# Will this change to a Trainium2 kernel pass its check?

The kernel runs 3 model parts in a row (pythia, gemma, granited) on the 8 cores of one Trainium2 chip. It is written with Tile and Bass and kept as a source tree under src/, which a build step joins into one file. The check builds it, runs it in the instruction-level simulator with the race detector on, and compares the outputs with a reference. The source before the change passes.

## The change

~~~diff
--- a/src/common/arena.py
+++ b/src/common/arena.py
@@ -9,7 +9,9 @@
 G = HA + 20 * KB
 RECV = G + 18 * KB
 RING = RECV + 10 * KB
-RING_END = 191 * KB
+G2 = 173 * KB
+RING_END = G2
+END = G2 + 18 * KB
 class Arena:
     def __init__(self, tc, stack):
         self.sbuf = stack.enter_context(tc.sbuf_pool(name="arena", bufs=1))
--- a/src/common/exchange.py
+++ b/src/common/exchange.py
@@ -1,32 +1,28 @@
-from src.common import arena
-from src.common.env import BF16, GROUPS, P
-def gather(env, out, src, pattern, stream=None, **sizes):
-    with env.tc.collective(replica_groups=GROUPS, shared_outs=[out], sems=1, stream=stream) as cc:
-        (recv,) = cc.sems
-        inc = cc.remote_dma_broadcast_einops(out, src, remote_sem=recv, repeat=pattern, sizes=sizes)
-        cc.wait_inc(recv, inc, acquire=[out])
-def scatter(env, out, src, pattern, stream=None, **sizes):
-    with env.tc.collective(replica_groups=GROUPS, shared_outs=[out], sems=1, stream=stream) as cc:
-        (recv,) = cc.sems
-        inc = cc.remote_dma_broadcast_einops(out, src, remote_sem=recv, rearrange=pattern, sizes=sizes)
-        cc.wait_inc(recv, inc, acquire=[out])
-def to_owners(env, part, stream):
-    recv = env.arena.sb("recv", list(part.shape), BF16, arena.RECV)
-    scatter(env, recv[:], part[:], "R (S p) a c -> S (R p) a c", stream)
-    return recv
+from src.common.env import GROUPS
 class Round:
-    def __init__(self, env, stream, outs):
-        self.env, self.outs, self.turn = env, outs, 0
-        self.opened = env.tc.collective(replica_groups=GROUPS, shared_outs=[o[:] for o in outs], sems=len(outs), stream=stream)
-    def __enter__(self):
+    def __init__(self, env, stream, outs, count):
+        self.turn, self.sent = 0, {}
+        self.opened = env.tc.collective(replica_groups=GROUPS, shared_outs=[o[:] for o in outs], sems=count, stream=stream)
         self.cc = self.opened.__enter__()
-        return self
-    def __exit__(self, *what):
-        return self.opened.__exit__(*what)
-    def gather(self, src, pattern):
-        out, sem = self.outs[self.turn], self.cc.sems[self.turn]
+    def close(self):
+        self.opened.__exit__(None, None, None)
+    def _send(self, out, src, **how):
+        sem = self.cc.sems[self.turn]
+        inc = self.cc.remote_dma_broadcast_einops(out, src, remote_sem=sem, **how)
+        self.sent[self.turn] = (sem, inc, out)
         self.turn += 1
-        inc = self.cc.remote_dma_broadcast_einops(out[:], src, remote_sem=sem, repeat=pattern)
-        self.cc.wait_inc(sem, inc, acquire=[out[:]])
-        return out
+        return self.turn - 1
+    def gather(self, out, src, pattern):
+        return self._send(out, src, repeat=pattern)
+    def scatter(self, out, src, pattern):
+        return self._send(out, src, rearrange=pattern)
+    def arrive(self, turn, block=False):
+        sem, inc, out = self.sent.pop(turn)
+        self.cc.wait_inc(sem, inc, acquire=[out], block_collective=block)
+def gather(env, out, src, pattern, stream):
+    one = Round(env, stream, [out], 1)
+    one.arrive(one.gather(out, src, pattern))
+    one.close()
+def to_owners(ex, recv, part):
+    ex.arrive(ex.scatter(recv[:], part[:], "R (S p) a c -> S (R p) a c"))
 
--- a/src/common/order.py
+++ b/src/common/order.py
@@ -5,11 +5,9 @@
     for gen in gens:
         for _ in gen:
             pass
-def weave(main, *fills, after=None):
+def weave(main, *fills):
     for n, _ in enumerate(main):
         for gen, at, every in fills:
             if n >= at and (n - at) % every == 0:
                 step(gen)
-        if after:
-            after(n)
 
--- a/src/common/owner.py
+++ b/src/common/owner.py
@@ -6,6 +6,7 @@
 BF_AT = [at + 2560 for at in KEEP_AT]
 SQ_AT, T_AT, H_AT, R_AT = (arena.X + 7680 + n for n in (0, 1280, 3840, 5120))
 ROWS_AT = [arena.X + 13312, arena.X + 18432]
+LAST_ROWS_AT = [arena.RECV, arena.RECV + 5120]
 def sum_tokens(env, recv):
     tiles = recv.shape[2] // P
     pieces = []
@@ -13,7 +14,7 @@
         ps = env.state["att"].next("own_sum", [P, n, TOKENS])
         for j in range(n):
             for a in range(2):
-                env.stream.mark = env.nc.tensor.matmul(ps[:, j, 16 * a : 16 * a + 16], lhsT=recv[:, a, P * (lo + j) : P * (lo + j + 1)], rhs=env.consts.token[:], start=True, stop=True)
+                env.nc.tensor.matmul(ps[:, j, 16 * a : 16 * a + 16], lhsT=recv[:, a, P * (lo + j) : P * (lo + j + 1)], rhs=env.consts.token[:], start=True, stop=True)
         pieces.append((ps, lo, n))
     return pieces
 def squares(env, pieces, tiles):
@@ -33,9 +34,9 @@
     return r.unsqueeze(1).to_broadcast([P, n, TOKENS])
 def over_tokens(cols, n):
     return cols.unsqueeze(2).to_broadcast([P, n, TOKENS])
-def rows(env, half, y):
+def rows(env, y, at):
     tiles = y.shape[1]
-    out = env.arena.sb("own_rows", [TOKENS, tiles, P], BF16, ROWS_AT[half])
+    out = env.arena.sb("own_rows", [TOKENS, tiles, P], BF16, at)
     for lo in range(0, tiles, 8):
         n = min(8, tiles - lo)
         ps = env.state["tp"].next("own_rows_t", [TOKENS, n, P], BF16)
@@ -44,8 +45,8 @@
         env.nc.vector.tensor_copy(out=out[:, lo : lo + n, :], in_=ps[:])
         yield
     return out
-def publish(env, half, y, dest):
-    mine = yield from rows(env, half, y)
+def publish(env, half, y, dest, at):
+    mine = yield from rows(env, y, at)
     width = y.shape[1] * P
     every = env.nc.dram_tensor(f"all_{dest.name}{half}", [CORES, TOKENS, width], BF16)
     exchange.gather(env, every[:, :, :], mine[:].rearrange("t k p -> t (k p)"), "R t c -> S R t c", "out")
--- a/src/common/stream.py
+++ b/src/common/stream.py
@@ -1,8 +1,6 @@
 from dataclasses import dataclass
-from concourse import mybir
 from src.common import arena
 from src.common.env import BF16, P
-SYNC = mybir.DependencyInfo(mybir.DependencyClass.Sync, mybir.DependencyReason.DATA)
 @dataclass
 class Load:
     name: str
@@ -11,7 +9,7 @@
     width: int
     pieces: object
     inner: int = 1
-    cut: int = 0
+    run: int = 0
 class Weight:
     def __init__(self, load):
         self.load, self.pages = load, []
@@ -24,14 +22,11 @@
         self.env = env
         self.free = [(arena.RING, arena.RING_END)]
         self.queue, self.held = [], {}
-        self.paced = False
-        self.mark = None
     def add(self, loads):
         for load in loads:
             self.held[load.name] = Weight(load)
             self.queue += [(load, lo) for lo in range(0, load.rows, load.per)]
-        if not self.paced:
-            self.pump()
+        self.pump()
     def give(self, base, end):
         merged = []
         for a, b in sorted(self.free + [(base, end)]):
@@ -40,10 +35,8 @@
             else:
                 merged.append((a, b))
         self.free = merged
-    def tick(self, pages=1):
-        self.pump(pages, self.mark)
-    def pump(self, pages=None, after=None):
-        while self.queue and pages != 0:
+    def pump(self):
+        while self.queue:
             load, lo = self.queue[0]
             hi = min(load.rows, lo + load.per)
             shape = [P, hi - lo, load.width]
@@ -52,17 +45,13 @@
             if at is None:
                 return
             self.queue.pop(0)
-            pages = pages and pages - 1
             self.free = [(a + size if a == at else a, b) for a, b in self.free if (a, b) != (at, at + size)]
             tile = self.env.arena.sb(f"w_{load.name}_{lo}", shape, BF16, at)
             self.held[load.name].pages.append((tile, at, size))
-            step = load.cut or hi - lo
-            for k in range(lo, hi, step):
-                for part, src in load.pieces(tile[:, k - lo : min(hi, k + step) - lo], k, min(hi, k + step)):
-                    dma = self.env.nc.sync.dma_start(out=part, in_=src)
-                    if after:
-                        self.env.tc.add_manual_dep(dma.ins, after.ins.name, SYNC, reason="pace")
-                        after = None
+            for part, src in load.pieces(tile[:], lo, hi):
+                run = load.run or part.shape[-1]
+                for n in range(0, part.shape[-1], run):
+                    self.env.nc.sync.dma_start(out=part[..., n : min(n + run, part.shape[-1])], in_=src[..., n : min(n + run, part.shape[-1])])
     def get(self, name):
         w = self.held[name]
         assert len(w.pages) == -(-w.load.rows // w.load.per), (name, len(w.pages), self.queue[:1], self.free)
@@ -71,8 +60,7 @@
         for name in names:
             for _, at, size in self.held.pop(name).pages:
                 self.give(at, at + size)
-        if not self.paced:
-            self.pump()
+        self.pump()
 def rows_of(src):
     return lambda t, lo, hi: [(t, src[:, lo:hi])]
 
--- a/src/gemma/config.py
+++ b/src/gemma/config.py
@@ -1,9 +1,9 @@
-from src.common.arena import G, HA, NT, X
+from src.common.arena import G2, HA, NT, X
 T, D, HD, FF = 512, 2304, 256, 1152
 KT = D // 128
 EPS = 1e-6
 SCALE, CAP = 0.0625, 50.0
-HT_AT = [G, G + 9216]
+RUN = 256
 QKT_AT = HA
 V_AT = HA + 4096
 MIXT_AT = HA + 6144
@@ -14,7 +14,7 @@
 HID_AT = HA
 GELU_AT = [HA + 18432, HA + 19456]
 ROT_RAW_AT = [X + 20 * 1024, X + 21 * 1024]
-PART_AT = [NT, NT + 10240]
+PART_AT = {"gm_part": [NT, NT + 10240], "gm_down": [G2, G2 + 9216]}
 EIGHT = ("core_a", "core_b", "hbm")
 SHARD = {
     "gemma_w_q": (None, EIGHT),
--- a/src/gemma/mlp.py
+++ b/src/gemma/mlp.py
@@ -4,22 +4,22 @@
 CHUNK = 384
 TILES = CHUNK // P
 def o_loads(env):
-    return [Load("gemma_o", 2, 1, c.D, rows_of(env.ins["gemma_w_o"].rearrange("(k p) n -> p k n", p=P)))]
+    return [Load("gemma_o", 2, 1, c.D, rows_of(env.ins["gemma_w_o"].rearrange("(k p) n -> p k n", p=P)), run=c.RUN)]
 def mlp_loads(env):
     def cols(name, s, k, n):
         src = env.ins[name][:, s * n : (s + 1) * n].rearrange("(k p) n -> p k n", p=P)
-        return Load(f"{name}{s}", k, k // 3, n, rows_of(src))
+        return Load(f"{name}{s}", k, k // 3, n, rows_of(src), run=c.RUN if n > CHUNK else 0)
     pairs = [cols(name, s, c.KT, CHUNK) for s in range(c.FF // CHUNK) for name in ("gemma_w_gate", "gemma_w_up")]
     return pairs + [cols("gemma_w_down", s, c.FF // P, 2 * CHUNK) for s in range(c.D // CHUNK // 2)]
 def rows_out(env, half, name, kt, lhs, rhs, done=lambda s: None):
     nc, st = env.nc, env.state
-    part = st["gm"][f"part{half}"] = env.arena.sb(f"{name}{half}", [P, 2, c.D], BF16, c.PART_AT[half])
+    part = st["gm"][f"part{half}"] = env.arena.sb(f"{name}{half}", [P, 2, c.D], BF16, c.PART_AT[name][half])
     for s in range(c.D // CHUNK):
         for a in range(2):
             toks = slice(P * (2 * half + a), P * (2 * half + a) + P)
             acc = st["acc"].next(name, [P, CHUNK])
             for k in range(kt):
-                env.stream.mark = nc.tensor.matmul(acc[:], lhsT=lhs(k, toks), rhs=rhs(k, s), start=k == 0, stop=k == kt - 1)
+                nc.tensor.matmul(acc[:], lhsT=lhs(k, toks), rhs=rhs(k, s), start=k == 0, stop=k == kt - 1)
             copy = nc.scalar.copy if a else nc.vector.tensor_copy
             copy(out=part[:, a, s * CHUNK : (s + 1) * CHUNK], in_=acc[:])
             if a and half:
@@ -42,7 +42,7 @@
         for j, name in enumerate(names):
             w = env.stream.get(name)
             for k in range(c.KT):
-                env.stream.mark = nc.tensor.matmul(acc[:, j], lhsT=w.at(k, slice(m * P, m * P + P)), rhs=toks[:, k], start=k == 0, stop=k == c.KT - 1)
+                nc.tensor.matmul(acc[:, j], lhsT=w.at(k, slice(m * P, m * P + P)), rhs=toks[:, k], start=k == 0, stop=k == c.KT - 1)
             if j == 0:
                 yield
         g = a.sb("gm_gelu", [P, 256], BF16, c.GELU_AT[m % 2])
--- a/src/gemma/owner.py
+++ b/src/gemma/owner.py
@@ -1,7 +1,14 @@
-from src.common import exchange, owner
+from src.common import arena, exchange, owner
 from src.common.env import ALU, BF16, CORES, F32, P
 from src.gemma import config as c
-def spread(env, half, x, gain):
+def open_round(env, name, width, at, stream):
+    gm = env.state["gm"]
+    recv = env.state["recv"] = env.arena.sb("recv", [P, 2, width], BF16, arena.RECV)
+    gm[name] = [env.arena.sb(f"{name}{half}", [P, CORES, c.KT, owner.TOKENS], BF16, at + 9216 * half) for half in range(2)]
+    env.state["ex"] = exchange.Round(env, stream, [recv, *gm[name]], 4)
+def arrive(env, block=False):
+    env.state["ex"].arrive(env.state["gm"].pop("sent"), block)
+def spread(env, x, gain, into):
     nc, a, gm = env.nc, env.arena, env.state["gm"]
     sq = owner.squares(env, [(x, 0, c.KT)], c.KT)
     yield
@@ -10,14 +17,12 @@
     nc.vector.tensor_tensor(out=t[:], in0=x, in1=owner.over_tiles(r, c.KT), op=ALU.mult)
     h = a.sb("own_h", [P, c.KT, owner.TOKENS], BF16, owner.H_AT)
     nc.vector.tensor_tensor(out=h[:], in0=t[:], in1=owner.over_tokens(gm[gain], c.KT), op=ALU.mult)
-    every = a.sb(f"h_t{half}", [P, CORES, c.KT, owner.TOKENS], BF16, c.HT_AT[half])
-    exchange.gather(env, every[:], h[:], "R f k t -> S f R k t", half)
-    return every
+    gm["sent"] = env.state["ex"].gather(into[:], h[:], "R f k t -> S f R k t")
 def add_normed(env, half, x, gain, out):
     nc, gm = env.nc, env.state["gm"]
-    recv = exchange.to_owners(env, gm[f"part{half}"], half)
+    exchange.to_owners(env.state["ex"], env.state["recv"], gm[f"part{half}"])
     yield
-    pieces = owner.sum_tokens(env, recv)
+    pieces = owner.sum_tokens(env, env.state["recv"])
     sq = owner.squares(env, pieces, c.KT)
     yield
     r = owner.token_rstd(env, sq, c.EPS)
@@ -27,13 +32,12 @@
     nc.vector.tensor_tensor(out=t[:], in0=t[:], in1=owner.over_tokens(gm[gain], c.KT), op=ALU.mult)
     nc.vector.tensor_tensor(out=out, in0=x, in1=t[:], op=ALU.add)
 def enter(env, half):
-    gm = env.state["gm"]
-    gm.setdefault("h", {})[half] = yield from spread(env, half, env.state[f"y0{half}"][:, 0 : c.KT], "g_a")
+    yield from spread(env, env.state[f"y0{half}"][:, 0 : c.KT], "g_a", env.state["gm"]["h"][half])
 def middle(env, half):
     gm = env.state["gm"]
     x2 = gm[f"x2{half}"] = env.arena.sb(f"x2{half}", [P, c.KT, owner.TOKENS], F32, owner.KEEP_AT[half])
     yield from add_normed(env, half, env.state[f"y0{half}"][:, 0 : c.KT], "g_a2", x2[:])
-    gm.setdefault("h2", {})[half] = yield from spread(env, half, x2[:], "g_m")
+    yield from spread(env, x2[:], "g_m", gm["h2"][half])
 def leave(env, half):
     y = env.state[f"y1{half}"] = env.arena.sb(f"y1{half}", [P, c.KT, owner.TOKENS], BF16, owner.BF_AT[half])
     yield from add_normed(env, half, env.state["gm"][f"x2{half}"][:], "g_m2", y[:])
--- a/src/gemma/qkv.py
+++ b/src/gemma/qkv.py
@@ -14,7 +14,7 @@
     acc = env.state["acc"].next("gm_qkv", [P, 2, 256])
     for m in range(2):
         for k in range(c.KT):
-            env.stream.mark = nc.tensor.matmul(acc[:, m], lhsT=w.at(k, slice(m * P, m * P + P)), rhs=toks[:, k], start=k == 0, stop=k == c.KT - 1)
+            nc.tensor.matmul(acc[:, m], lhsT=w.at(k, slice(m * P, m * P + P)), rhs=toks[:, k], start=k == 0, stop=k == c.KT - 1)
         yield acc
     if half == 1:
         env.stream.done(name)
--- a/src/granited/config.py
+++ b/src/granited/config.py
@@ -1,15 +1,16 @@
-from src.common.arena import G, HA, NT
+from src.common.arena import G2, HA, NT, X
 LAYERS, B, D, HEADS, HD, PAST, FF = 3, 32, 2048, 4, 64, 256, 512
 KT = D // 128
 OWN = KT // 8
 EPS = 1e-5
 SCALE = 0.125
 RESIDUAL = 0.5
-CUT = 2048
-ENTRY_AT = NT
-ROUND_AT = [NT + 4096, NT + 11264]
-KT_AT = [G, G + 8192]
-SMALL_AT, SMALL_END = HA + 9216, HA + 20480
+RUN = 256
+ENTRY_AT = NT + 16384
+ROUND_AT = [G2, G2 + 7168]
+KT_AT = [HA + 9216, HA]
+X0_AT = HA + 17408
+SMALL_AT, SMALL_END = X + 13312, X + 23552
 EIGHT = ("core_a", "core_b", "hbm")
 SHARD = {
     "granited_w_q": (None, None, EIGHT),
--- a/src/granited/layers.py
+++ b/src/granited/layers.py
@@ -10,17 +10,18 @@
             fill()
             order.step(keys, turns)
         between(layer)
-        with residual.open_round(env, layer) as ex:
-            key, value = attention.queries(env, layer, feats)
-            mix = attention.run(env, layer, key, value)
-            residual.add(env, mlp.attention_out(env, layer, ex, mix, wait), c.RESIDUAL)
-            feats = residual.share(env, ex, (layer, "g_m"))
-            wait(2)
-            residual.add(env, mlp.run(env, layer, ex, feats, lambda: wait(2)), c.RESIDUAL / 2)
-            if layer < last:
-                feats = residual.share(env, ex, (layer + 1, "g_a"))
-                wait()
-            order.finish(keys)
-            if layer == last:
-                residual.store(env, ex)
+        ex = residual.open_round(env, layer)
+        key, value = attention.queries(env, layer, feats)
+        mix = attention.run(env, layer, key, value)
+        residual.add(env, mlp.attention_out(env, layer, ex, mix, wait), c.RESIDUAL)
+        feats = residual.share(env, ex, (layer, "g_m"))
+        wait(2)
+        residual.add(env, mlp.run(env, layer, ex, feats, lambda: wait(2)), c.RESIDUAL / 2)
+        if layer < last:
+            feats = residual.share(env, ex, (layer + 1, "g_a"))
+            wait()
+        order.finish(keys)
+        if layer == last:
+            residual.store(env, ex)
+        ex.close()
 
--- a/src/granited/mlp.py
+++ b/src/granited/mlp.py
@@ -8,10 +8,10 @@
     tiles = CORES * n
     for m in range(c.OWN):
         for k in range(tiles):
-            env.stream.mark = nc.tensor.matmul(acc[:, m, :], lhsT=w.at(k, slice(m * P, m * P + P)), rhs=every[:, k // n, k % n, :], start=k == 0, stop=k == tiles - 1)
+            nc.tensor.matmul(acc[:, m, :], lhsT=w.at(k, slice(m * P, m * P + P)), rhs=every[:, k // n, k % n, :], start=k == 0, stop=k == tiles - 1)
     return acc
 def attention_out(env, layer, ex, mix, fill):
-    every = ex.gather(mix[:], "R f k t -> S f R k t")
+    every = ex.share(mix, "R f k t -> S f R k t")
     fill()
     acc = own_columns(env, "gr_o", weights.get(env, layer, "w_o"), every)
     weights.done(env, layer, "w_o")
@@ -37,7 +37,7 @@
     nc.vector.tensor_tensor(out=u[:], in0=u[:], in1=g[:], op=ALU.mult)
     hid = tile("hid", [P, n, c.B], BF16)
     nc.vector.scalar_tensor_tensor(out=hid[:], in0=t[:], scalar=1.0, in1=u[:], op0=ALU.add, op1=ALU.mult)
-    every = ex.gather(hid[:], "R f k t -> S f R k t")
+    every = ex.share(hid, "R f k t -> S f R k t")
     fill()
     out = own_columns(env, "gr_down", weights.get(env, layer, "w_down"), every)
     weights.done(env, layer, "w_down")
--- a/src/granited/residual.py
+++ b/src/granited/residual.py
@@ -1,5 +1,5 @@
 from concourse import bass
-from src.common import exchange, norm
+from src.common import arena, exchange, norm
 from src.common.env import ACT, ALU, BF16, CORES, F32, P
 from src.granited import config as c
 class Feats:
@@ -9,18 +9,30 @@
     nc, a, st = env.nc, env.arena, env.state["gr"]
     own = st["small"].tile("entry", [P, c.KT, 16], BF16)
     nc.vector.tensor_copy(out=own[:], in_=env.state["y10"][:, 0 : c.KT, 0:16])
-    every = a.sb("gr_entry", [P, CORES, c.KT, 16], BF16, c.ENTRY_AT)
-    exchange.gather(env, every[:], own[:], "R f k t -> S f R k t", "g0")
+    every, ex = env.state["entry"], env.state["ex"]
+    env.state["entry_sent"] = ex.gather(every[:], own[:], "R f k t -> S f R k t")
     yield
-    raw = st["small"].tile("x0", [P, c.KT, 2, 16], BF16)
+    raw = a.sb("gr_x0", [P, c.KT, 2, 16], BF16, c.X0_AT)
     nc.vector.tensor_copy(out=raw[:], in_=every[:, 0:2].rearrange("f r k p -> f k r p"))
-    gained = st["small"].tile("x0g", [P, c.KT, c.B], BF16)
+    gained = a.sb("gr_x0g", [P, c.KT, c.B], BF16, c.X0_AT + 1024)
     flat = raw[:].rearrange("f k r p -> f k (r p)")
     nc.vector.tensor_tensor(out=gained[:], in0=flat, in1=st["cols"][:, 0 : c.KT].unsqueeze(2).to_broadcast([P, c.KT, c.B]), op=ALU.mult)
     from_all = st["x"] = st["small"].tile("x", [P, c.OWN, c.B], F32)
     pid = nc.vector.partition_id()
     nc.vector.tensor_copy(out=from_all[:], in_=flat[:, bass.ds(pid * c.OWN, c.OWN), :])
     st["entry"] = Feats(lambda k: gained[:, k, :], flat)
+class LayerRound(exchange.Round):
+    def __init__(self, env, stream, outs, count):
+        super().__init__(env, stream, outs, count)
+        self.outs = iter(outs)
+    def share(self, src, pattern):
+        out = next(self.outs)
+        self.arrive(self.gather(out[:], src[:], pattern))
+        return out
+def open_entry(env):
+    recv = env.state["recv"] = env.arena.sb("recv", [P, 2, 2304], BF16, arena.RECV)
+    every = env.state["entry"] = env.arena.sb("gr_entry", [P, CORES, c.KT, 16], BF16, c.ENTRY_AT)
+    env.state["ex"] = exchange.Round(env, "c", [recv, every], 3)
 def open_round(env, layer):
     last = layer == c.LAYERS - 1
     shapes = [(2,), (2, c.OWN), (c.FF // P,), (c.OWN,) if last else (2, c.OWN)]
@@ -28,7 +40,7 @@
     for n, shape in enumerate(shapes):
         outs.append(env.arena.sb(f"gr_all{n}", [P, CORES, *shape, c.B], BF16, at))
         at += 2048 if n else 1024
-    return exchange.Round(env, f"g{layer % 2}", outs)
+    return LayerRound(env, f"g{layer % 2}", outs, 4)
 def add(env, acc, scale):
     st = env.state["gr"]
     env.nc.vector.scalar_tensor_tensor(out=st["x"][:], in0=acc[:], scalar=scale, in1=st["x"][:], op0=ALU.mult, op1=ALU.add)
@@ -39,7 +51,7 @@
     for j in range(c.OWN):
         nc.vector.tensor_scalar_mul(out=pay[:, 0, j, :], in0=st["x"][:, j, :], scalar1=st["cols"][:, at + j : at + j + 1])
     nc.scalar.copy(out=pay[:, 1], in_=st["x"][:])
-    every = ex.gather(pay[:], "R f g k t -> S f R g k t")
+    every = ex.share(pay, "R f g k t -> S f R g k t")
     return Feats(lambda k: every[:, k // c.OWN, 0, k % c.OWN, :], every[:, :, 1])
 def squares(env, feats):
     sq = env.state["gr"]["small"].tile("sq", [P, c.KT, c.B], BF16)
@@ -59,7 +71,7 @@
     nc, a, st = env.nc, env.arena, env.state["gr"]
     xb = st["small"].tile("xb", [P, c.OWN, c.B], BF16)
     nc.vector.tensor_copy(out=xb[:], in_=st["x"][:])
-    every = ex.gather(xb[:], "R f k t -> S f R k t")
+    every = ex.share(xb, "R f k t -> S f R k t")
     rows = a.sb("gr_rows", [c.B, c.KT, P], BF16, c.ENTRY_AT)
     for h in range(2):
         ps = env.state["tp"].next("gr_rows_t", [c.B, 8, P], BF16)
--- a/src/granited/weights.py
+++ b/src/granited/weights.py
@@ -7,7 +7,7 @@
     rows = lambda ap: ap.rearrange("(k p) n -> p k n", p=P)
     def one(name, src, per, inner=1):
         _, n, width = src.shape
-        return Load(f"gr{layer}_{name}", n, per, width, rows_of(src), inner=inner, cut=max(1, c.CUT // (2 * width)))
+        return Load(f"gr{layer}_{name}", n, per, width, rows_of(src), inner=inner, run=c.RUN)
     def cache(name):
         return one(name, get(name)[:, 0].rearrange("b (s h) e -> s b (h e)", h=2), 16)
     down = get("w_down").rearrange("(r p m) n -> p r (m n)", p=P, m=4)
--- a/src/pythia/owner.py
+++ b/src/pythia/owner.py
@@ -18,10 +18,11 @@
     x = env.state[f"py_res{half}"] = env.arena.sb(f"xof{half}", [P, c.KT, owner.TOKENS], F32, owner.KEEP_AT[half])
     nc.vector.tensor_tensor(out=x[:], in0=ps[:], in1=owner.over_tokens(env.state["py"]["out_bias"][:], c.KT), op=ALU.add)
 def run(env, half):
+    ex = env.state["ex"]
     x = env.state[f"py_res{half}"]
     y = env.state[f"y0{half}"] = env.arena.sb(f"y0{half}", [P, c.KT, owner.TOKENS], BF16, owner.BF_AT[half])
-    recv = exchange.to_owners(env, env.state[f"py_part{half}"], half)
+    exchange.to_owners(ex, env.state["recv"], env.state[f"py_part{half}"])
     yield
-    for ps, lo, n in owner.sum_tokens(env, recv):
+    for ps, lo, n in owner.sum_tokens(env, env.state["recv"]):
         env.nc.vector.tensor_tensor(out=y[:, lo : lo + n], in0=ps[:], in1=x[:, lo : lo + n], op=ALU.add)
 
--- a/src/schedule.py
+++ b/src/schedule.py
@@ -90,70 +90,65 @@
         for half in range(2):
             yield
             py_owner.residual(env, half)
+    gm_owner.open_round(env, "h", c.D, arena.G, "a")
     weave(py_mlp.out(env, 0), (prepare(), 1, 1))
     own = st["own_chain"] = [chain(py_owner.run(env, half), gm_owner.enter(env, half)) for half in range(2)]
     step(own[0])
-    stream.mark = None
-    def late(n):
-        stream.paced = n >= 8
-    weave(py_mlp.out(env, 1), (own[0], 3, 1), after=late)
+    weave(py_mlp.out(env, 1), (own[0], 3, 1))
 def gemma(env):
     st, stream = env.state, env.stream
     own = st["own_chain"]
     finish(own[0])
+    gm_owner.arrive(env, block=True)
     step(own[1])
-    tick = lambda *at: lambda n: stream.tick() if n in at else None
-    publish = owner.publish(env, 0, st["y00"], env.outs[0])
     gm_qkv.start(env)
-    weave(gm_qkv.run(env, 0), (own[1], 3, 1), after=tick(3, 4))
+    weave(gm_qkv.run(env, 0), (own[1], 3, 1))
     attention = [gm_attention.run(env, half) for half in range(2)]
     gm_qkv.turn_values(env, 0)
     step(attention[0])
     finish(own[1])
-    finish(attention[0])
-    weave(gm_mlp.attention_out(env, 0), (publish, 3, 3))
+    gm_owner.arrive(env)
+    st["ex"].close()
+    gm_owner.open_round(env, "h2", gm_config.D, arena.G2, "b")
+    finish(attention[0], gm_mlp.attention_out(env, 0))
     middle = [gm_owner.middle(env, half) for half in range(2)]
     step(middle[0])
-    weave(gm_qkv.run(env, 1), (middle[0], 3, 1), after=tick(3, 4))
-    finish(publish)
-    publish = owner.publish(env, 1, st["y01"], env.outs[0])
+    weave(gm_qkv.run(env, 1), (middle[0], 3, 1))
+    stream.give(arena.G, arena.RECV)
+    stream.pump()
     gm_qkv.turn_values(env, 1)
     step(attention[1])
     step(middle[0])
     step(attention[1])
-    finish(middle[0], attention[1])
-    weave(gm_mlp.attention_out(env, 1), (publish, 3, 3))
+    finish(middle[0], attention[1], gm_mlp.attention_out(env, 1))
+    gm_owner.arrive(env, block=True)
     step(middle[1])
+    stream.give(arena.NT, gr_config.ENTRY_AT)
+    stream.pump()
     gm_mlp.start(env)
-    weave(gm_mlp.gate_up(env, 0, 0), (middle[1], 3, 1), after=tick(0, 1, 2, 3, 4))
+    weave(gm_mlp.gate_up(env, 0, 0), (middle[1], 3, 1))
     weave(gm_mlp.gate_up(env, 0, 1), (middle[1], 0, 1))
     finish(middle[1])
-    stream.paced = False
-    stream.pump()
+    gm_owner.arrive(env)
+    st["ex"].close()
     gr_tables.fetch(env)
-    for half, s in ((1, 0), (1, 1), (0, 2), (1, 2)):
-        weave(gm_mlp.gate_up(env, half, s), (publish, 2, 2))
-    finish(publish)
+    publish = [owner.publish(env, half, st[f"y0{half}"], env.outs[0], owner.ROWS_AT[half]) for half in range(2)]
+    for n, (half, s) in enumerate(((1, 0), (1, 1), (0, 2), (1, 2))):
+        weave(gm_mlp.gate_up(env, half, s), (publish[n // 2], 2, 2))
+    finish(*publish)
+    gr_residual.open_entry(env)
     gr_tables.build(env)
     finish(gm_mlp.down(env, 0))
     leave = [gm_owner.leave(env, half) for half in range(2)]
     step(leave[0])
     keys = gr_attention.turn_keys(env, 0)
-    def start():
-        yield from leave[0]
-        yield from gr_residual.enter(env)
-    st["gr_start"] = start()
-    weave(gm_mlp.down(env, 1), (st["gr_start"], 4, 2), (keys, 1, 3))
+    start = st["gr_start"] = chain(leave[0], gr_residual.enter(env))
+    weave(gm_mlp.down(env, 1), (start, 4, 2), (keys, 1, 3))
     finish(keys)
-    stream.give(arena.HA, gr_config.SMALL_AT)
-    stream.pump()
+    st["ex"].arrive(st["entry_sent"], block=True)
     step(leave[1])
-    def rest():
-        yield from leave[1]
-        stream.give(arena.RECV, arena.RING)
-        stream.give(*arena.CONSTS["gemma"])
-        stream.pump()
-    st["gm_leave"] = rest()
+    st["gm_leave"] = leave[1]
+    st["ex"].close()
 def granited(env):
     st = env.state
     finish(st["gr_start"])
@@ -161,7 +156,8 @@
     def between(layer):
         if layer == 1:
             finish(st["gm_leave"])
-            out.extend(owner.publish(env, half, st[f"y1{half}"], env.outs[1]) for half in range(2))
+            env.stream.give(*arena.CONSTS["gemma"])
+            out.extend(owner.publish(env, half, st[f"y1{half}"], env.outs[1], owner.LAST_ROWS_AT[half]) for half in range(2))
             for o in out:
                 step(o, 4)
     gr_layers.run(env, lambda: step(st["gm_leave"]), between)
~~~

## Review

The diff moves many tiles to new offsets, adds G2 at 173 KB and shortens the ring. Which steps of the generators stand in what order at the start of src/schedule.py before the change?

~~~text
$ cat -n src/schedule.py | sed -n '1,80p'
1	from contextlib import ExitStack
2	from itertools import chain
3	from src.common import arena, owner
4	from src.common.arena import Arena, Banks
5	from src.common.consts import Consts, fetch_rows, rows_to_columns, split
6	from src.common.env import Env
7	from src.common.order import finish, step, weave
8	from src.common.stream import Stream
9	from src.gemma import attention as gm_attention
10	from src.gemma import config as gm_config
11	from src.gemma import mlp as gm_mlp
12	from src.gemma import owner as gm_owner
13	from src.gemma import qkv as gm_qkv
14	from src.gemma import tables as gm_tables
15	from src.granited import attention as gr_attention
16	from src.granited import config as gr_config
17	from src.granited import layers as gr_layers
18	from src.granited import residual as gr_residual
19	from src.granited import tables as gr_tables
20	from src.granited import weights as gr_weights
21	from src.pythia import attention as py_attention
22	from src.pythia import config as c
23	from src.pythia import front as py_front
24	from src.pythia import mlp as py_mlp
25	from src.pythia import owner as py_owner
26	from src.pythia import qkv as py_qkv
27	def run(tc, ins, outs):
28	    with ExitStack() as stack:
29	        env = Env(tc, ins, outs)
30	        env.arena = Arena(tc, stack)
31	        env.stream = Stream(env)
32	        env.state.update(acc=Banks(env.arena, [0, 1, 2, 3]), tp=Banks(env.arena, [4, 5]), att=Banks(env.arena, [6, 7]))
33	        with tc.manual_schedule():
34	            pythia(env)
35	            gemma(env)
36	            granited(env)
37	def pythia(env):
38	    st, stream = env.state, env.stream
39	    py_front.load_x(env, 0)
40	    py_front.load_x(env, 1)
41	    py_front.load_x(env, 2)
42	    py_front.load_x(env, 3)
43	    stream.add(py_qkv.loads(env))
44	    env.consts = Consts(env)
45	    rows, tables = py_front.fetch_vectors(env), py_qkv.fetch_tables(env)
46	    py_front.start(env)
47	    first, second = py_front.normalize_dve(env, 0), py_front.normalize_act(env, 1)
48	    step(second)
49	    step(first, 5)
50	    step(second)
51	    finish(first, second)
52	    py_front.vectors(env, rows)
53	    py_qkv.tables(env, *tables)
54	    stream.add(py_mlp.up_loads(env) + py_mlp.out_loads(env) + gm_qkv.loads(env) + gm_mlp.o_loads(env) + gm_mlp.mlp_loads(env))
55	    for layer in range(3):
56	        stream.add(gr_weights.loads(env, layer))
57	    py_qkv.start(env)
58	    turn = [py_front.turn(env, 0), py_front.turn(env, 1)]
59	    step(turn[0], 2)
60	    weave(py_qkv.products(env, 0), (turn[0], 0, 1), (py_front.normalize_act(env, 3), 0, 1), (stats := py_front.normalize_dve(env, 2), 0, 1), (stats, 0, 1))
61	    finish(turn[0], stats)
62	    step(turn[1], 2)
63	    evac = [py_qkv.evacuate(env, 0), py_qkv.evacuate(env, 1)]
64	    weave(py_qkv.products(env, 1), (turn[1], 0, 1), (evac[0], 1, 2))
65	    finish(turn[1], evac[0])
66	    py_front.mlp_branch(env)
67	    env.consts.later(env)
68	    gm_tables.fetch(env)
69	    names = ("b_o", "b_down")
70	    biases = fetch_rows(env, "common", "biases", [env.ins[f"pythia_{name}"] for name in names])
71	    gains = fetch_rows(env, "gemma", "gains", [env.ins[f"gemma_{name}"] for name in gm_tables.GAINS])
72	    step(evac[1])
73	    py_attention.start(env)
74	    st["own"] = Banks(env.arena, [2, 3])
75	    acc, st["acc"] = st["acc"], Banks(env.arena, [0, 1])
76	    attention = py_attention.run(env)
77	    def fill():
78	        finish(evac[1])
79	        yield from attention
80	        py_mlp.gelu(env)
~~~

Those lines showed the setup and the start of pythia, not the changed hunk. How do the phases follow in src/schedule.py before the change?

~~~text
$ cat -n src/schedule.py | sed -n '80,155p'
80	        py_mlp.gelu(env)
81	    weave(py_mlp.up(env), (fills := fill(), 0, 1))
82	    finish(fills)
83	    st["acc"] = acc
84	    for half in range(2):
85	        py_owner.fetch_x(env, half)
86	    def prepare():
87	        py_owner.bias(env, split(rows_to_columns(env, "common", "biases", biases), names, c.KT))
88	        yield
89	        yield from gm_tables.build(env, split(rows_to_columns(env, "gemma", "gains", gains), gm_tables.GAINS, gm_config.KT))
90	        for half in range(2):
91	            yield
92	            py_owner.residual(env, half)
93	    weave(py_mlp.out(env, 0), (prepare(), 1, 1))
94	    own = st["own_chain"] = [chain(py_owner.run(env, half), gm_owner.enter(env, half)) for half in range(2)]
95	    step(own[0])
96	    stream.mark = None
97	    def late(n):
98	        stream.paced = n >= 8
99	    weave(py_mlp.out(env, 1), (own[0], 3, 1), after=late)
100	def gemma(env):
101	    st, stream = env.state, env.stream
102	    own = st["own_chain"]
103	    finish(own[0])
104	    step(own[1])
105	    tick = lambda *at: lambda n: stream.tick() if n in at else None
106	    publish = owner.publish(env, 0, st["y00"], env.outs[0])
107	    gm_qkv.start(env)
108	    weave(gm_qkv.run(env, 0), (own[1], 3, 1), after=tick(3, 4))
109	    attention = [gm_attention.run(env, half) for half in range(2)]
110	    gm_qkv.turn_values(env, 0)
111	    step(attention[0])
112	    finish(own[1])
113	    finish(attention[0])
114	    weave(gm_mlp.attention_out(env, 0), (publish, 3, 3))
115	    middle = [gm_owner.middle(env, half) for half in range(2)]
116	    step(middle[0])
117	    weave(gm_qkv.run(env, 1), (middle[0], 3, 1), after=tick(3, 4))
118	    finish(publish)
119	    publish = owner.publish(env, 1, st["y01"], env.outs[0])
120	    gm_qkv.turn_values(env, 1)
121	    step(attention[1])
122	    step(middle[0])
123	    step(attention[1])
124	    finish(middle[0], attention[1])
125	    weave(gm_mlp.attention_out(env, 1), (publish, 3, 3))
126	    step(middle[1])
127	    gm_mlp.start(env)
128	    weave(gm_mlp.gate_up(env, 0, 0), (middle[1], 3, 1), after=tick(0, 1, 2, 3, 4))
129	    weave(gm_mlp.gate_up(env, 0, 1), (middle[1], 0, 1))
130	    finish(middle[1])
131	    stream.paced = False
132	    stream.pump()
133	    gr_tables.fetch(env)
134	    for half, s in ((1, 0), (1, 1), (0, 2), (1, 2)):
135	        weave(gm_mlp.gate_up(env, half, s), (publish, 2, 2))
136	    finish(publish)
137	    gr_tables.build(env)
138	    finish(gm_mlp.down(env, 0))
139	    leave = [gm_owner.leave(env, half) for half in range(2)]
140	    step(leave[0])
141	    keys = gr_attention.turn_keys(env, 0)
142	    def start():
143	        yield from leave[0]
144	        yield from gr_residual.enter(env)
145	    st["gr_start"] = start()
146	    weave(gm_mlp.down(env, 1), (st["gr_start"], 4, 2), (keys, 1, 3))
147	    finish(keys)
148	    stream.give(arena.HA, gr_config.SMALL_AT)
149	    stream.pump()
150	    step(leave[1])
151	    def rest():
152	        yield from leave[1]
153	        stream.give(arena.RECV, arena.RING)
154	        stream.give(*arena.CONSTS["gemma"])
155	        stream.pump()
~~~

The diff splits sends from arrivals in src/gemma/owner.py, and the schedule calls arrive after weaves. Where do the yields stand in add_normed and spread, so that a send or a read falls in a given step?

~~~text
$ cat -n src/gemma/owner.py | sed -n '1,45p'
1	from src.common import exchange, owner
2	from src.common.env import ALU, BF16, CORES, F32, P
3	from src.gemma import config as c
4	def spread(env, half, x, gain):
5	    nc, a, gm = env.nc, env.arena, env.state["gm"]
6	    sq = owner.squares(env, [(x, 0, c.KT)], c.KT)
7	    yield
8	    r = owner.token_rstd(env, sq, c.EPS)
9	    t = a.sb("own_t", [P, c.KT, owner.TOKENS], F32, owner.T_AT)
10	    nc.vector.tensor_tensor(out=t[:], in0=x, in1=owner.over_tiles(r, c.KT), op=ALU.mult)
11	    h = a.sb("own_h", [P, c.KT, owner.TOKENS], BF16, owner.H_AT)
12	    nc.vector.tensor_tensor(out=h[:], in0=t[:], in1=owner.over_tokens(gm[gain], c.KT), op=ALU.mult)
13	    every = a.sb(f"h_t{half}", [P, CORES, c.KT, owner.TOKENS], BF16, c.HT_AT[half])
14	    exchange.gather(env, every[:], h[:], "R f k t -> S f R k t", half)
15	    return every
16	def add_normed(env, half, x, gain, out):
17	    nc, gm = env.nc, env.state["gm"]
18	    recv = exchange.to_owners(env, gm[f"part{half}"], half)
19	    yield
20	    pieces = owner.sum_tokens(env, recv)
21	    sq = owner.squares(env, pieces, c.KT)
22	    yield
23	    r = owner.token_rstd(env, sq, c.EPS)
24	    t = env.arena.sb("own_t", [P, c.KT, owner.TOKENS], F32, owner.T_AT)
25	    for ps, lo, n in pieces:
26	        nc.vector.tensor_tensor(out=t[:, lo : lo + n], in0=ps[:], in1=owner.over_tiles(r, n), op=ALU.mult)
27	    nc.vector.tensor_tensor(out=t[:], in0=t[:], in1=owner.over_tokens(gm[gain], c.KT), op=ALU.mult)
28	    nc.vector.tensor_tensor(out=out, in0=x, in1=t[:], op=ALU.add)
29	def enter(env, half):
30	    gm = env.state["gm"]
31	    gm.setdefault("h", {})[half] = yield from spread(env, half, env.state[f"y0{half}"][:, 0 : c.KT], "g_a")
32	def middle(env, half):
33	    gm = env.state["gm"]
34	    x2 = gm[f"x2{half}"] = env.arena.sb(f"x2{half}", [P, c.KT, owner.TOKENS], F32, owner.KEEP_AT[half])
35	    yield from add_normed(env, half, env.state[f"y0{half}"][:, 0 : c.KT], "g_a2", x2[:])
36	    gm.setdefault("h2", {})[half] = yield from spread(env, half, x2[:], "g_m")
37	def leave(env, half):
38	    y = env.state[f"y1{half}"] = env.arena.sb(f"y1{half}", [P, c.KT, owner.TOKENS], BF16, owner.BF_AT[half])
39	    yield from add_normed(env, half, env.state["gm"][f"x2{half}"][:], "g_m2", y[:])
~~~

In src/gemma/owner.py the send to owners comes before the first yield, and the gather comes after the last yield of spread. The diff gives G2, NT, HA and X new tenants. Where is each named offset set, and which lines of src place tiles there?

~~~text
$ grep -rnE '\b(arena\.)?(X|NT|G|HA|RECV|RING|RING_END|KB|CONSTS)\b *([+=,)]|\])' src
src/pythia/config.py:1:from src.common.arena import G, HA, NT, X
src/pythia/config.py:11:QKT_AT = G + 7680
src/pythia/config.py:12:P_AT = [X, X + 1024]
src/pythia/config.py:13:PT_AT = [X + 2048, X + 3072]
src/pythia/config.py:14:MIXN_AT = [X + 4096, X + 4736]
src/pythia/config.py:16:MIXT_AT = HA + 10240
src/pythia/config.py:17:PART_AT = [NT, NT + 10240]
src/pythia/config.py:18:ROT_AT = [X + 5376, X + 6656]
src/pythia/front.py:13:    t = env.arena.sb(f"x{i}", [P, c.D], BF16, c.X + i * 2 * c.D)
src/pythia/front.py:18:    st["py_n_t"] = a.sb("n_t", [P, c.KT, c.T], BF16, c.NT)
src/pythia/front.py:19:    st["py_h_a"] = a.sb("h_a", [P, c.KT, c.T], BF16, c.HA)
src/pythia/front.py:34:    junk = env.arena.sb("ln_junk", [P, c.D], BF16, arena.RECV)
src/schedule.py:148:    stream.give(arena.HA, gr_config.SMALL_AT)
src/schedule.py:153:        stream.give(arena.RECV, arena.RING)
src/gemma/config.py:1:from src.common.arena import G, HA, NT, X
src/gemma/config.py:6:HT_AT = [G, G + 9216]
src/gemma/config.py:8:V_AT = HA + 4096
src/gemma/config.py:9:MIXT_AT = HA + 6144
src/gemma/config.py:10:S_AT = [HA + 8192, HA + 9728]
src/gemma/config.py:11:P_AT = [HA + 11264, HA + 12032]
src/gemma/config.py:12:PT_AT = [HA + 12800, HA + 13568]
src/gemma/config.py:13:ROPE_AT = [HA + 14336, HA + 16384]
src/gemma/config.py:15:GELU_AT = [HA + 18432, HA + 19456]
src/gemma/config.py:16:ROT_RAW_AT = [X + 20 * 1024, X + 21 * 1024]
src/gemma/config.py:17:PART_AT = [NT, NT + 10240]
src/common/owner.py:5:KEEP_AT = [arena.X, arena.X + 3840]
src/common/owner.py:7:SQ_AT, T_AT, H_AT, R_AT = (arena.X + 7680 + n for n in (0, 1280, 3840, 5120))
src/common/owner.py:8:ROWS_AT = [arena.X + 13312, arena.X + 18432]
src/common/arena.py:3:KB = 1024
src/common/arena.py:4:CONSTS = {"common": (0, 4 * KB), "pythia": (4 * KB, 9 * KB), "gemma": (9 * KB, 14 * KB), "granited": (4 * KB, 9 * KB)}
src/common/arena.py:6:X = ACT0
src/common/arena.py:7:NT = X + 24 * KB
src/common/arena.py:8:HA = NT + 20 * KB
src/common/arena.py:9:G = HA + 20 * KB
src/common/arena.py:10:RECV = G + 18 * KB
src/common/arena.py:11:RING = RECV + 10 * KB
src/common/arena.py:12:RING_END = 191 * KB
src/common/stream.py:25:        self.free = [(arena.RING, arena.RING_END)]
src/common/exchange.py:14:    recv = env.arena.sb("recv", list(part.shape), BF16, arena.RECV)
src/granited/config.py:1:from src.common.arena import G, HA, NT
(43 lines in all)
~~~

The schedule lines and src/gemma/owner.py show that chain, step, weave and finish fix the order. The diff's Round leans on the collective and its wait. Where does lib define block_collective, shared_outs and a collective?

~~~text
$ grep -rnE 'block_collective|def collective|def wait_inc|def remote_dma_broadcast_einops|shared_outs' lib/concourse
(library or docs, not printed)
~~~

The grep on the offsets showed the arena chain X, NT, HA, G, RECV, RING; by the diff h2 and gm_down go to G2, while h stays at G and gm_part at NT. The second grep pointed to lib/concourse/tile.py 607 to 806 and open_sends.py 656. What must a second send into the same tile have behind it?

~~~text
$ cat -n lib/concourse/tile.py | sed -n '596,675p'
(library or docs, not printed)
~~~

The grep pointed to lib/concourse/tile.py 727 to 806 for wait_inc with block_collective. The diff passes False for most arrivals and True for three. What does an unblocked arrival guarantee about the wait for the semaphore?

~~~text
$ cat -n lib/concourse/tile.py | sed -n '727,806p'
(library or docs, not printed)
~~~

The rule text at lib/concourse/open_sends.py 656, found by the grep, names a missing Pool wait. The diff sends twice into recv and closes rounds after an unblocked arrive. Which condition makes that check reject a kernel?

~~~text
$ cat -n lib/concourse/open_sends.py | sed -n '596,672p'
(library or docs, not printed)
~~~

By the wait_inc docstring in lib/concourse/tile.py, whatever this core reads or writes later in the buffers named in acquire waits for the arrivals, and a blocking arrival also holds this collective's later sends. In the diff gr_residual.enter reads every after its yield, but the arrival stands after the weave of down. How often does down yield in that weave?

~~~text
$ cat -n src/gemma/mlp.py | sed -n '14,70p'
14	def rows_out(env, half, name, kt, lhs, rhs, done=lambda s: None):
15	    nc, st = env.nc, env.state
16	    part = st["gm"][f"part{half}"] = env.arena.sb(f"{name}{half}", [P, 2, c.D], BF16, c.PART_AT[half])
17	    for s in range(c.D // CHUNK):
18	        for a in range(2):
19	            toks = slice(P * (2 * half + a), P * (2 * half + a) + P)
20	            acc = st["acc"].next(name, [P, CHUNK])
21	            for k in range(kt):
22	                env.stream.mark = nc.tensor.matmul(acc[:], lhsT=lhs(k, toks), rhs=rhs(k, s), start=k == 0, stop=k == kt - 1)
23	            copy = nc.scalar.copy if a else nc.vector.tensor_copy
24	            copy(out=part[:, a, s * CHUNK : (s + 1) * CHUNK], in_=acc[:])
25	            if a and half:
26	                done(s)
27	            yield
28	def attention_out(env, half):
29	    mixt, w = env.state["gm"]["mixt"], env.stream.get("gemma_o")
30	    yield from rows_out(env, half, "gm_part", 2, lambda k, toks: mixt[:, k, toks], lambda k, s: w.at(k, slice(s * CHUNK, (s + 1) * CHUNK)))
31	    if half:
32	        env.stream.done("gemma_o")
33	def start(env):
34	    env.state["gm"]["hid"] = env.arena.sb("gm_hid", [P, c.FF // P, c.T], BF16, c.HID_AT)
35	def gate_up(env, half, s):
36	    nc, st, a = env.nc, env.state, env.arena
37	    gm = st["gm"]
38	    toks = gm["h2"][half][:].rearrange("f r k (a p) -> f k a r p", a=2)
39	    names = [f"gemma_w_gate{s}", f"gemma_w_up{s}"]
40	    for m in range(TILES):
41	        acc = st["acc"].next("gm_gu", [P, 2, 256])
42	        for j, name in enumerate(names):
43	            w = env.stream.get(name)
44	            for k in range(c.KT):
45	                env.stream.mark = nc.tensor.matmul(acc[:, j], lhsT=w.at(k, slice(m * P, m * P + P)), rhs=toks[:, k], start=k == 0, stop=k == c.KT - 1)
46	            if j == 0:
47	                yield
48	        g = a.sb("gm_gelu", [P, 256], BF16, c.GELU_AT[m % 2])
49	        nc.scalar.activation(out=g[:], in_=acc[:, 0], func=ACT.Gelu_apprx_tanh)
50	        nc.vector.tensor_tensor(out=gm["hid"][:, TILES * s + m, 256 * half : 256 * half + 256], in0=acc[:, 1], in1=g[:], op=ALU.mult)
51	        yield
52	    if half:
53	        env.stream.done(*names)
54	def down(env, half):
55	    hid, get = env.state["gm"]["hid"], env.stream.get
56	    def done(s):
57	        if s % 2:
58	            env.stream.done(f"gemma_w_down{s // 2}")
59	    def rhs(k, s):
60	        return get(f"gemma_w_down{s // 2}").at(k, slice((s % 2) * CHUNK, (s % 2 + 1) * CHUNK))
61	    yield from rows_out(env, half, "gm_down", c.FF // P, lambda k, toks: hid[:, k, toks], rhs, done)
~~~

The entry gather's step number in the weave decides whether its reader comes before the arrival. The diff's hunk in src/common/order.py shows weave but not step. What does step do, and on which values of n does weave step a fill?

~~~text
$ cat -n src/common/order.py | sed -n '1,16p'
1	def step(gen, n=1):
2	    for _ in range(n):
3	        next(gen, None)
4	def finish(*gens):
5	    for gen in gens:
6	        for _ in gen:
7	            pass
8	def weave(main, *fills, after=None):
9	    for n, _ in enumerate(main):
10	        for gen, at, every in fills:
11	            if n >= at and (n - at) % every == 0:
12	                step(gen)
13	        if after:
14	            after(n)
~~~

Lines 17, 18 and 27 of src/gemma/mlp.py give down 6 times 2 yields, so the weave steps start at n 4, 6, 8 and 10. At n 8 enter copies every, before the diff's arrive. Where does lib/concourse/tile.py treat a read of a shared out that has not been acquired?

~~~text
$ grep -rnE '(before|without|no|not|never).{0,50}(acquire|announc|arriv|wait_inc)|unacquired|uninit|[Uu]nwritten|reads? .*before .*(written|arriv)' lib/concourse/tile.py
(library or docs, not printed)
~~~

The grep on the collective pointed to lib/concourse/tile.py line 952 for the broadcast send and 980 for its assertion. Does that send count as a local write of the out tile, so that a later copy of it waits for anything?

~~~text
$ cat -n lib/concourse/tile.py | sed -n '952,1031p'
(library or docs, not printed)
~~~

src/common/order.py 8-12 steps a fill whenever n reaches its turn, so start is stepped at n 4, 6, 8 and 10. The tile.py lines did not settle whether the send counts as a local write of out; nothing there announces arrivals. Uses of G2 by ring pages, the NT give against gm_part1 and X tenants stay open. What does the check report?

## Verdict

1. The change parts the gathers of spread and of the entry from their arrivals. Before, exchange.gather called wait_inc with acquire=[out] in the same call, so any later reader waited.
2. In gr_residual.enter the new entry gather is sent, the generator yields, and its next step copies every into gr_x0. The arrival for entry_sent stands in src/schedule.py after weave(down 1) and finish(keys).
3. src/gemma/mlp.py 17, 18 and 27 give down 2304 / 384 = 6 times 2 = 12 yields, n 0 to 11. src/common/order.py 8-12 with (start, 4, 2) steps at n 4, 6, 8, 10. step(leave[0]) already reached src/gemma/owner.py 19. n 4 runs 20-22, n 6 runs 23-28 and the gather, n 8 copies every. No arrival of this gather has been traced, so peers' writes and this copy have no order.
4. recv reuse closes: the second scatter follows a blocking arrive in all three rounds, and a wait_inc with block_collective=True (tile.py 746-749) holds this collective's later sends. The gathered data depend on the sums that read recv.
5. Each send has its own slot, so no count is shared within a round.
6. h2 and gm_down share G2, but down follows all gate_up calls in the schedule.
7. Open: give(NT, ENTRY_AT) beside gm_part1, and the new X and HA tenants of granited; likely ordered by Tile's tracking, weighed below step 3.
8. Step 3 weighs most: likely reported as a data race on gr_entry, with a bad read as the lesser possibility.

Forecast: data race.

## The check

~~~text
tile_stack_pythia_gemma_granited.py: 29 modules, 1396 lines
E   concourse.bass_interp.WorkerRaceCondition: Worker process crashed during simulation: 1 (exit code 1), 2 (exit code 1), 3 (exit code 1), 4 (exit code 1), 5 (exit code 1), 6 (exit code 1), 7 (exit code 1), 8 (exit code 1)
E   Worker 1 raised bass_rust.RaceCondition: Multi-core race on gr_entry_3477: prior op issued by core 0, current op issued by core 0 (detected on core 0)
E   READ(gr_entry_3477) without proper synchronization with prior op WRITE(gr_entry_3477) that updates collective_3_88 to 18, but this READ only waited on collective_3_88 >= 16.
E   Prior Instruction I-3813 :  PL RemoteDMABroadcastHostgenTriggerAnt wait:S[DVE_88]>=428 out=[dt.bfloat16@gr_entry_3477_set:[[2048, 128], [1, 2048]]] in=[dt.bfloat16@gr_entry_3811_set:[[256, 128], [1, 256]]] contiguous_bytes=512 remote_sem=104 remote_sem_name=collective_3_88 local_sem_update=SyncUpdate(sync_type='semaphore', id=129, ant_name='DMAHOSTGEN0_88', update_mode='sem-add-imm', update_value=16, update_reg=None) src_stride_d=0 src_stride_i=262144 src_stride_j=0 dst_stride_s=512 dst_stride_i=262144 dst_stride_j=0 dim_i=128 dim_j=1 dst_shared=False cce=0 cce_dtype=0 replica_group_size=8 port_peer_only=False  layer=timed_kernel
E   Current Instruction I-3862 : DVE TensorCopy wait:S[DMAHOSTGEN0_88]>=80 out=[dt.bfloat16@gr_x0_3861_set:[[512, 128], [1, 512]]] in=[dt.bfloat16@gr_entry_3477_set:[[2048, 128], [16, 16], [256, 2], [1, 16]]]  update:S[DVE_88]++1 layer=timed_kernel
E   Prior WRITE AP: PhysicalAccessPattern(ap=[[2048, 128], [1, 256]], offset=0, dtype=dt.bfloat16, dynamic_ap_info=None, memref='gr_entry_3477', memsetref='gr_entry_3477_set', shape_register=None, bass_ap=None)
E   Current READ AP: PhysicalAccessPattern(ap=[[2048, 128], [16, 16], [256, 2], [1, 16]], offset=0, dtype=dt.bfloat16, dynamic_ap_info=None, memref='gr_entry_3477', memsetref='gr_entry_3477_set', shape_register=None, bass_ap=None)
E   Shadow view of prior WRITE:273
E   Shadow view of current READ:2017
E   Prior Instruction Traceback:
E     File "test_sim_stack_pythia_gemma_granited.py", line 1161, in test_tile_stack_pythia_gemma_granited
E       _rtest()
E     File "test_sim_stack_pythia_gemma_granited.py", line 867, in test_tile_stack_pythia_gemma_granited
E       _ret = tile_stack_pythia_gemma_granited_kernel(tc, ins, outs)
E     File "src/main.py:8, in tile_stack_pythia_gemma_granited_kernel
E       schedule__run(tc, ins, outs)
E     File "src/schedule.py:35, in schedule__run
E       schedule__gemma(env)
E     File "src/schedule.py:146, in schedule__gemma
E       common_order__weave(gemma_mlp__down(env, 1), (start, 4, 2), (keys, 1, 3))
E     File "src/common/order.py:12, in common_order__weave
E       common_order__step(gen)
E     File "src/common/order.py:3, in common_order__step
E       next(gen, None)
E     File "src/granited/residual.py:13, in granited_residual__enter
E       env.state["entry_sent"] = ex.gather(every[:], own[:], "R f k t -> S f R k t")
E     File "src/common/exchange.py:16, in gather
E       return self._send(out, src, repeat=pattern)
E     File "src/common/exchange.py:11, in _send
E       inc = self.cc.remote_dma_broadcast_einops(out, src, remote_sem=sem, **how)
E     File "concourse/tile.py", line 989, in remote_dma_broadcast_einops
E     File "concourse/bass.py", line 830, in remote_dma_broadcast_einops
E   Current Instruction Traceback:
E     File "test_sim_stack_pythia_gemma_granited.py", line 1161, in test_tile_stack_pythia_gemma_granited
E       _rtest()
E     File "test_sim_stack_pythia_gemma_granited.py", line 867, in test_tile_stack_pythia_gemma_granited
E       _ret = tile_stack_pythia_gemma_granited_kernel(tc, ins, outs)
E     File "src/main.py:8, in tile_stack_pythia_gemma_granited_kernel
...
E     File "src/granited/residual.py:16, in granited_residual__enter
E       nc.vector.tensor_copy(out=raw[:], in_=every[:, 0:2].rearrange("f r k p -> f k r p"))
E   caused by RuntimeError: in instruction I-3862: OpDebugInfo(OpDebugInfoData { op_name: None, tensorizer_id: None, filename: Some("tile_stack_pythia_gemma_granited.py"), lineno: Some(594), bass_funcname: Some("granited_residual__enter"), kernel_name: Some("test_tile_stack_pythia_gemma_granited:timed_kernel"), 
E   (The other workers' errors are in this exception's `raised`, and on stderr.)
1 failed
~~~

## Finding the cause

The check answered with a RaceCondition on gr_entry. This patch puts the arrival between the gather and its reader. Does the check then pass, or does one of the placements left open above show itself?

The message names a READ of gr_entry by the DVE TensorCopy I-3862 (src/granited/residual.py 16), which has waited for collective_3 only up to 16, while the gather of line 13 updates it to 18. The change made Round.gather a bare send and placed the entry gather's arrive in src/schedule.py after weave(down 1) and finish(keys). The weave has 12 turns and steps start at n 4, 6, 8 and 10: n 6 issues the gather and yields, n 8 resumes at the copy. When the copy is traced, no wait_inc has announced the arrivals with acquire on gr_entry, so the copy waits for the send's DMAHOSTGEN0 count and for none of this gather's arrivals. Before the change, exchange.gather announced them before the yield. The patch traces the arrival before the copy and keeps it blocking, because step(leave[1]) sends into recv again.

~~~diff
--- a/src/granited/residual.py
+++ b/src/granited/residual.py
@@ -12,6 +12,7 @@
     every, ex = env.state["entry"], env.state["ex"]
     env.state["entry_sent"] = ex.gather(every[:], own[:], "R f k t -> S f R k t")
     yield
+    ex.arrive(env.state["entry_sent"], block=True)
     raw = a.sb("gr_x0", [P, c.KT, 2, 16], BF16, c.X0_AT)
     nc.vector.tensor_copy(out=raw[:], in_=every[:, 0:2].rearrange("f r k p -> f k r p"))
     gained = a.sb("gr_x0g", [P, c.KT, c.B], BF16, c.X0_AT + 1024)
--- a/src/schedule.py
+++ b/src/schedule.py
@@ -145,7 +145,6 @@
     start = st["gr_start"] = chain(leave[0], gr_residual.enter(env))
     weave(gm_mlp.down(env, 1), (start, 4, 2), (keys, 1, 3))
     finish(keys)
-    st["ex"].arrive(st["entry_sent"], block=True)
     step(leave[1])
     st["gm_leave"] = leave[1]
     st["ex"].close()
~~~

The race on gr_entry should be gone, since the copy at n 8 follows the announced arrival, and the scatter of leave[1] still stands behind the executed Pool wait. The kernel likely passes; the remaining risk is one of the moved tiles whose tenants were not all read.

~~~text
tile_stack_pythia_gemma_granited.py: 29 modules, 1396 lines
Relative error of output 0 in the simulator: 4.063e-03
Relative error of output 1 in the simulator: 6.368e-03
Relative error of output 2 in the simulator: 7.577e-03
1 passed
~~~

The fix was run again with one part left out at a time (lines of the changed kernel):
- src/granited/residual.py:15: needed; without it: E   concourse.tile_slot_turns.TwoHolders: two holders share a slot of the ring of collective semaphores, or a kept semaphore: I-4921, InstRemoteDMABroadcastHostgenTriggerAnt from src/common/exchange.p
- src/schedule.py:148: needed; without it: E   KeyError: 1

## Why

In the changed kernel, enter of src/granited/residual.py sends the gather into gr_entry and yields; its arrive stood in src/schedule.py after weave(gm_mlp.down(env, 1)) and finish(keys). That weave steps the generator start at n 4, 6, 8 and 10: n 6 issues the gather, n 8 copies gr_entry into gr_x0. The check raised a RaceCondition on that copy, which had waited for collective_3 only up to 16, while the gather updates it to 18. With the arrive moved into enter, ahead of the copy, the check passed; it was blocking in both places. In these runs, the copy of gr_entry raced where it was traced before its gather's arrivals were announced, and the kernel passed where the announcement came between gather and copy.

Read before the verdict: src/schedule.py:1-80, src/schedule.py:80-155, src/gemma/owner.py:1-45, lib/concourse/tile.py:596-675, lib/concourse/tile.py:727-806, lib/concourse/open_sends.py:596-672, src/gemma/mlp.py:14-70, src/common/order.py:1-16, lib/concourse/tile.py:952-1031.
